# Will this change to a Trainium2 kernel pass its check?

The kernel runs 3 model parts in a row (loftr, citri, dsdec) on the 8 cores of one Trainium2 chip. It is written with Tile and Bass and kept as a source tree under src/, which a build step joins into one file. The check builds it, runs it in the instruction-level simulator with the race detector on, and compares the outputs with a reference. The source before the change passes.

## The change

~~~diff
--- a/src/dsdec/run.py
+++ b/src/dsdec/run.py
@@ -11,10 +11,12 @@
             cache.piece(k, s, i, engine, (), bank)
         warm.spin(k, 1, bank=4)
 def beside_sums(k):
-    with Section(k, "beside_sums", pe="ident lat3 b0 b1 " + k.rest.touches(20), act="latT b0", dve="latT b1") as s:
+    with Section(k, "beside_sums", pe="ident ones lat0 lat3 b0 b1 b3 b5 " + k.rest.touches(20), act="latT b0", dve="latT b1 b3") as s:
         for i, engine, bank in ((6, "act", 0), (7, "dve", 1)):
             cache.piece(k, s, i, engine, (), bank)
-        s.pe(k.rest.steps(20)[0])
+        k.rest.steps(20)
+        cache.piece(k, s, 1, "dve", (), 3)
+        warm.spin(k, 5, bank=5)
 def fill(k, *names):
     with Section(k, "fill_" + names[0], pool=" ".join(names)) as s:
         absorb.fill(k, s, *names)
--- a/src/loftr/mix.py
+++ b/src/loftr/mix.py
@@ -19,7 +19,7 @@
         wait(v, marks[t])
         marks[t] = s.dve(v.reciprocal(k["inv"][0:rows, n, :], k["inv"][0:rows, n, :]))
     return marks
-def run(k, s, ready):
+def run(k, s, ready, meanwhile):
     nc, v, done = k.nc, k.nc.vector, {}
     inverse = denominators(k, s, ready)
     for t, (first, rows, banks) in TILES.items():
@@ -35,6 +35,7 @@
             wait(v, done[t, half], inverse[t])
             out = k["mix" + t][0:rows, 256 * half:256 * half + 256].rearrange("p (h n) -> p h n", n=HEAD)
             done[t, half] = s.dve(v.tensor_tensor(out, num, inv, ALU.mult))
+    meanwhile()
     marks = []
     for half, bank in enumerate(TURN):
         ps = k.bank16(bank)[:, 0:2 * TOKENS].rearrange("p (c t) -> p c t", c=2)
--- a/src/loftr/run.py
+++ b/src/loftr/run.py
@@ -28,7 +28,7 @@
                  dve="vecs b_q1 qm qe qT b2 b3") as s:
         query.run(k, s)
         attn_out.start(k)
-        warm.spin(k, 6, bank=4)
+        warm.spin(k, 8, bank=4)
 def middle(k):
     with Section(k, "loftr_middle",
                  pe="land_state ident sx qT mixa mixb mixT pick bias1 x2na x2nb h2T hidT xT_lo xT_hi un perm lat0 lat1 ones vec_rows2 "
@@ -44,13 +44,12 @@
             for i in numbers:
                 pieces.append(cache.piece(k, s, i, "act", pieces[-1] if pieces else (), bank))
         warm.spin(k, 3, bank=6)
-        mixed = mix.run(k, s, state_in)
+        mixed = mix.run(k, s, state_in, lambda: warm.spin(k, 5, bank=4))
         def behind_output():
+            warm.spin(k, 3, bank=6)
             piece(0, bank=4)
-            warm.spin(k, 3, bank=6)
-            piece(1, bank=4)
             later = vectors.turn(k, s, vectors.SECOND, "vec_rows2", "vecs2", 2)
-            warm.spin(k, 3, bank=6)
+            warm.spin(k, 4, bank=6)
             return later
         h2, x2 = attn_out.run(k, s, mixed, behind_output)
         warm.spin(k, 2, bank=6)
~~~

## Review

The change moves one cache piece from loftr_middle to beside_sums and adds spins. What do the sections of src/dsdec/run.py declare and run before and after beside_sums?

~~~text
$ cat -n src/dsdec/run.py | sed -n '1,70p'
1	from src.citri import finish, pool
2	from src.common import warm
3	from src.common.names import ACT
4	from src.common.sync import Section
5	from src.dsdec import absorb, cache, context, ffn, fresh, merge, project, scores
6	ROTATIONS = (12, 0), (13, 3)
7	LATS = " ".join(f"lat{b}" for b in range(6))
8	def turn_behind_norm(k):
9	    with Section(k, "cache_b", pe="lat1 lat2 ident ones b4 b5 b6 b7", act="latT b7", dve="latT b5 b6") as s:
10	        for i, engine, bank in ((3, "dve", 6), (4, "act", 7), (5, "dve", 5)):
11	            cache.piece(k, s, i, engine, (), bank)
12	        warm.spin(k, 1, bank=4)
13	def beside_sums(k):
14	    with Section(k, "beside_sums", pe="ident lat3 b0 b1 " + k.rest.touches(20), act="latT b0", dve="latT b1") as s:
15	        for i, engine, bank in ((6, "act", 0), (7, "dve", 1)):
16	            cache.piece(k, s, i, engine, (), bank)
17	        s.pe(k.rest.steps(20)[0])
18	def fill(k, *names):
19	    with Section(k, "fill_" + names[0], pool=" ".join(names)) as s:
20	        absorb.fill(k, s, *names)
21	def query(k):
22	    with Section(k, "dsdec_query",
23	                 pe="land_ysum sel w_sq mean16 squeezed w_ex sqT ones ident hT1 w_qd0 w_qd1 w_kv qn ukT qnT qr xT_lo xT_hi "
24	                    "w_uk b0 b1 b3 b5 b6 b7 " + k.rest.touches(12),
25	                 act="vecs2 squeezed gate xdT sqT qnT msg_q ukT b0 b3 b5 b6",
26	                 dve="vecs2 mean16 gate half_ls gls y48 x48 y48s yg xdT hT1 small qn kvs turns qc qs qr msg_q b0 b1 b2 b3 b4 b5 b7",
27	                 pool="small half") as s:
28	        spare = iter((lambda: k.rest.steps(3), lambda: k.rest.steps(3),
29	                      lambda: (last.append(s.pe(k.rest.steps(6)[0])), cache.keys_up(k, s), warm.spin(k, 3, bank=6))))
30	        last = []
31	        gate = pool.run(k, s, lambda: next(spare)())
32	        projected = project.run(k, s, [lambda half=half: finish.kept(k, s, half, gate) for half in range(2)],
33	                                lambda: last.append(finish.scaled(k, s, last[0])))
34	        finish.turned_x(k, last[1])
35	        absorb.run(k, s, *projected)
36	def wait_for_queries(k):
37	    with Section(k, "dsdec_wait", pe="ident ones yg lat4 lat5 rot b0 b2 b3 b4 b5 b6 b7", act="latT b2 b6",
38	                 dve="xdT xsel latT b4 b7") as s:
39	        last = {"act": (), "dve": ()}
40	        def piece(i, engine):
41	            last[engine] = cache.piece(k, s, i, engine, last[engine], 6 if engine == "act" else 7)
42	        finish.own(k, s)
43	        for engine in ("act", "dve"):
44	            s.early((engine, s.count[engine]), "y1")
45	        for i, engine in ((8, "act"), (9, "dve"), (10, "act"), (11, "dve")):
46	            piece(i, engine)
47	        merge.residual(k, s)
48	        for i, bank in ROTATIONS:
49	            cache.turn(k, s, i, bank)
50	        warm.spin(k, 2, bank=5)
51	def score(k):
52	    with Section(k, "dsdec_score", pe="ones q32 qd latT rotT new newT rotn rotnT ident b1 b5 b6 b7",
53	                 act="land_q land_k junk q32 qd p small rotT b3 b5", pool="small half",
54	                 dve="land_q land_k q32 small turns kc ks rotn g_c new newT rotnT rotT dots owner spread b0 b1 b5 b6") as s:
55	        ready = scores.operands(k, s)
56	        turned = [cache.take(k, s, i, engine, bank) for (i, bank), engine in zip(ROTATIONS, ("dve", "act"))]
57	        new = fresh.normed(k, s)
58	        dense = scores.dense(k, s)
59	        warm.spin(k, 2, bank=7)
60	        for t in range(2):
61	            scores.past(k, t, ready[t])
62	        top = scores.top(k, s, scores.rotations(k, s, *turned))
63	        warm.spin(k, 1, bank=7)
64	        fresh_T = fresh.turned(k, s, *new)
65	        warm.spin(k, 1, bank=7)
66	        scores.softmax(k, s, top, scores.new(k, s, dense, fresh_T))
67	        warm.spin(k, 5, bank=7)
68	def attend(k):
69	    with Section(k, "dsdec_context", pe=f"ones p spread spreadT p32 new ctx ident {LATS} b0 b4 b5 b6",
70	                 act="spreadT primed half b5", dve="p32 ctx small msg_c b0 b4 b6") as s:
~~~

The lines show beside_sums running pieces 6 and 7 and placing a pe mark on what k.rest.steps(20)[0] returns; the change drops that mark. How does cache.piece use the bank, the lat tiles, latT and the marks?

~~~text
$ cat -n src/dsdec/cache.py | sed -n '1,80p'
1	from src.common.sync import wait
2	from src.dsdec.config import LATC, OWN_HEADS, PASTC, SEQS
3	BANK, KEYS = {"dve": 6, "act": 7}, (3, 5)
4	PIECES = [(b, c) for b in range(SEQS) for c in range(0, LATC, 2)] + [(0, LATC), (4, LATC)]
5	def blocks(k, i):
6	    b, c = PIECES[i]
7	    if c < LATC:
8	        at = [(n, 128 * (c + x)) for x in range(2) for n in range(PASTC)]
9	        return [k[f"lat{b}"][:, n, lo:lo + 128] for n, lo in at], k["latT"][:, b, c:c + 2, :].rearrange("p x e -> p (x e)")
10	    top = min(b + 4, SEQS)
11	    return ([k["rot"][:, j, 128 * m:128 * m + 128] for j in range(b, top) for m in range(2)],
12	            k["rotT"][:, b:top, :, :].rearrange("p j m e -> p (j m e)"))
13	def turn(k, s, i, bank, *last):
14	    sources, ps = blocks(k, i)[0], k.bank16(bank)
15	    wait(k.nc.tensor, *last)
16	    for n, source in enumerate(sources):
17	        m = k.nc.tensor.transpose(ps[:, 128 * n:128 * n + 128], source, k["ident"][:, :])
18	    return s.pe(m)
19	def take(k, s, i, engine, bank, *ready):
20	    sources, out = blocks(k, i)
21	    ps = k.bank16(bank)[:, 0:128 * len(sources)]
22	    wait(k.nc.scalar if engine == "act" else k.nc.vector, *ready)
23	    return s.act(k.nc.scalar.copy(out, ps)) if engine == "act" else s.dve(k.nc.vector.tensor_copy(out, ps))
24	def piece(k, s, i, engine, last=(), bank=None):
25	    bank = BANK[engine] if bank is None else bank
26	    return (take(k, s, i, engine, bank, turn(k, s, i, bank, *last)),)
27	def keys_up(k, s):
28	    nc = k.nc
29	    turned = [k.bank16(bank)[:, 0:512] for bank in KEYS]
30	    for h in range(OWN_HEADS):
31	        for c in range(LATC):
32	            m = nc.tensor.transpose(turned[h][:, 128 * c:128 * c + 128], k["w_uk"][:, c, h, :], k["ident"][:, :])
33	    wait(nc.scalar, s.pe(m))
34	    for h in range(OWN_HEADS):
35	        s.act(nc.scalar.copy(k["ukT"][:, h, :], turned[h]))
~~~

cache.piece writes its bank from the tensor engine and copies it out on act or dve after the turn's mark. How do Section, its counts, its tile touches and its end semaphores work in src/common/sync.py?

~~~text
$ cat -n src/common/sync.py | sed -n '1,80p'
1	ENGINES = ("pe", "act", "dve", "pool")
2	def lines(tc):
3	    return {e: tc.alloc_semaphore(f"line_{e}") for e in ENGINES}
4	class Section:
5	    def __init__(self, k, name, **uses):
6	        self.k, self.uses, self.done = k, uses, {}
7	        self.count, self.marks = dict.fromkeys(ENGINES, 0), 0
8	        self.guard = k.tc.tile_critical(name=name, done=self.done)
9	    def __enter__(self):
10	        self.guard.__enter__()
11	        return self
12	    def __exit__(self, *error):
13	        if error[0] is None:
14	            for e, names in self.uses.items():
15	                assert self.count[e], f"{e} has no mark"
16	                self.early((self.k.lines[e], self.count[e]), names)
17	            assert all(e in self.uses for e in ENGINES if self.count[e]), "an engine's tensors are not listed"
18	        return self.guard.__exit__(*error)
19	    def early(self, mark, names):
20	        mark = (self.k.lines.get(mark[0], mark[0]), mark[1]) if isinstance(mark[0], str) else mark
21	        self.done.setdefault(mark, []).extend(self.k[n][:] for n in names.split())
22	    def _mark(self, engine, inst):
23	        self.marks += 1
24	        inst.then_inc(self.k.lines[engine], self.marks - self.count[engine])
25	        self.count[engine] = self.marks
26	        return self.k.lines[engine], self.marks
27	    def pe(self, inst):
28	        return self._mark("pe", inst)
29	    def act(self, inst):
30	        return self._mark("act", inst)
31	    def dve(self, inst):
32	        return self._mark("dve", inst)
33	    def pool(self, inst):
34	        return self._mark("pool", inst)
35	def wait(engine, *marks):
36	    for sem, count in marks:
37	        engine.wait_ge(sem, count)
~~~

Section maps each listed tile to the engine's last mark at exit. Does warm.spin place a mark, and which bank and tile does it touch?

~~~text
$ grep -rnE . src/common/warm.py
1:def spin(k, count, bank=7):
2:    one = k["ones"][:, 0:1]
3:    for _ in range(count):
4:        k.nc.tensor.matmul(k.bank(bank), one.to_broadcast([128, 128]), one.to_broadcast([128, 512]), start=True, stop=True)
5:def prime(k, s, func):
6:    return s.act(k.nc.scalar.activation(k["primed"][:, :], k["half"][:, :], func))
~~~

Spin marks nothing and writes the full 512 columns. How does the run in src/loftr/run.py lay out its sections, and what did the pieces and spins of behind_output sit among?

~~~text
$ cat -n src/loftr/run.py | sed -n '1,80p'
1	from src.citri import conv, taps
2	from src.common import vectors, warm
3	from src.common.names import ACT
4	from src.common.sync import Section
5	from src.dsdec import cache
6	from src.loftr import attn_out, handover, keys, mix, mlp, norm_in, query, state
7	from src.loftr.config import SIDE
8	def front(k):
9	    with Section(k, "loftr_front",
10	                 pe="ones vec_rows tap_rows xna xnb hT ident pick bias w_k w_v ka kb vxa vxb b0 b1 b2 b3 b4 b5 b6 b7",
11	                 act="primed half hT vecs kma kea kmb keb vxa b1 b4 b6 b7",
12	                 dve="xa xb stats statsb stat_a stat_b xna xnb vecs hT kma kmb kea keb ka kb vxb b0 b1 b2 b3 b5 b7",
13	                 pool="stat_a stat_b half") as s:
14	        warm.prime(k, s, ACT.Exp)
15	        warm.spin(k, 13, bank=6)
16	        normed = norm_in.normed(k, s, k["xa"][:, :], k["xb"][0:SIDE, :], k["xna"][:, :], k["xnb"][0:SIDE, :])
17	        early = vectors.turn(k, s, vectors.FIRST, "vec_rows", "vecs", 7)
18	        warm.spin(k, 5, bank=6)
19	        ready = norm_in.first(k, s, *normed, early, lambda: warm.spin(k, 3, bank=6))
20	        keys.biases(k)
21	        warm.spin(k, 4, bank=6)
22	        keys.run(k, s, ready)
23	        s.early(("act", s.count["act"]), "part")
24	        s.early(("dve", s.count["dve"]), "part")
25	        s.early(vectors.turn(k, s, vectors.TAPS, "tap_rows", "taps", 5), "taps")
26	def queries(k):
27	    with Section(k, "loftr_query", pe="hT w_q ones xa xb ident pick bias1 b2 b3 b4 b5 b7", act="qm qe",
28	                 dve="vecs b_q1 qm qe qT b2 b3") as s:
29	        query.run(k, s)
30	        attn_out.start(k)
31	        warm.spin(k, 6, bank=4)
32	def middle(k):
33	    with Section(k, "loftr_middle",
34	                 pe="land_state ident sx qT mixa mixb mixT pick bias1 x2na x2nb h2T hidT xT_lo xT_hi un perm lat0 lat1 ones vec_rows2 "
35	                    "b0 b1 b2 b3",
36	                 act="primed half sx mixT x2a x2b h2T hidT xT_hi edges cstat un hTc vecs2 latT b0 b1 b2 b3",
37	                 dve="sx inv mixa mixb mixT stats statsb stat_a stat_b x2na x2nb h2T x2a x2b ident taps diag_a xT_lo edges "
38	                     "cstats cstat un hTc vecs2 b0 b1 b2 b3",
39	                 pool="stat_a stat_b cstat half xT_lo xT_hi x48s") as s:
40	        state_in = state.run(k, s)
41	        warm.prime(k, s, ACT.Gelu_apprx_tanh)
42	        pieces = []
43	        def piece(*numbers, bank=None):
44	            for i in numbers:
45	                pieces.append(cache.piece(k, s, i, "act", pieces[-1] if pieces else (), bank))
46	        warm.spin(k, 3, bank=6)
47	        mixed = mix.run(k, s, state_in)
48	        def behind_output():
49	            piece(0, bank=4)
50	            warm.spin(k, 3, bank=6)
51	            piece(1, bank=4)
52	            later = vectors.turn(k, s, vectors.SECOND, "vec_rows2", "vecs2", 2)
53	            warm.spin(k, 3, bank=6)
54	            return later
55	        h2, x2 = attn_out.run(k, s, mixed, behind_output)
56	        warm.spin(k, 2, bank=6)
57	        hidden = mlp.up(k, s, h2)
58	        diag = taps.by_dve(k, s, 0)
59	        y = {("a", 0): mlp.down(k, s, "a", 0, hidden), ("b", 0): mlp.down(k, s, "b", 0, ready=[x2]), ("a", 1): mlp.down(k, s, "a", 1)}
60	        _, low = handover.run(k, s, 0, y["a", 0], y["b", 0])
61	        y["b", 1] = mlp.down(k, s, "b", 1)
62	        s.early(("pe", s.count["pe"]), "w_o w_mup w_mdown")
63	        conv.convolve(k, s, 0, low, diag)
64	        turned, high = handover.run(k, s, 1, y["a", 1], y["b", 1])
65	        for half, ready in enumerate((low, high)):
66	            handover.kept(k, s, half, ready)
67	        first = conv.convolve(k, s, 1)
68	        s.early(first, "diag_a")
69	        conv.convolve(k, s, 2, high)
70	        last = conv.convolve(k, s, 3)
71	        s.early(last, "diag_b b4 b5 b6 b7")
72	        piece(2, bank=3)
73	        warm.spin(k, 5, bank=4)
74	        normed = conv.normed(k, s, first, last)
75	        for mark in (y["b", 1], high):
76	            s.early(mark, "b4 b5")
77	        for mark in normed:
78	            s.early(mark, "b6 b7")
79	        conv.turned(k, s, *normed)
80	        for mark in (turned, y["b", 1]):
~~~

Which banks do mix.run's transposes, products and denominators use before and after the place of the new meanwhile call?

~~~text
$ cat -n src/loftr/mix.py | sed -n '1,60p'
1	from src.common.names import ALU
2	from src.common.sync import wait
3	from src.loftr.config import CHUNKS, HEAD, ROWS, SIDE, TOKENS
4	TILES = {"a": (0, ROWS, (0, 1)), "b": (ROWS, SIDE, (2, 3))}
5	DEN, AT, TURN = 4, 480, (6, 0)
6	def denominators(k, s, ready):
7	    nc, v, marks = k.nc, k.nc.vector, {}
8	    wait(nc.tensor, *ready)
9	    for n, (t, (first, rows, _)) in enumerate(TILES.items()):
10	        for c in range(CHUNKS):
11	            at = AT + 8 * n + 2 * c
12	            m = nc.tensor.matmul(k.bank(DEN)[0:rows, at:at + 2], k["qT"][:, c, first:first + rows],
13	                                 k["sx"][:, c, HEAD::HEAD + 1], start=True, stop=True)
14	        marks[t] = s.pe(m)
15	    wait(v, marks["b"])
16	    for n, (t, (_, rows, _)) in enumerate(TILES.items()):
17	        marks[t] = s.dve(v.tensor_scalar(k["inv"][0:rows, n, :], k.bank(DEN)[0:rows, AT + 8 * n:AT + 8 * n + 8], 1e-6, None, ALU.add))
18	    for n, (t, (_, rows, _)) in enumerate(TILES.items()):
19	        wait(v, marks[t])
20	        marks[t] = s.dve(v.reciprocal(k["inv"][0:rows, n, :], k["inv"][0:rows, n, :]))
21	    return marks
22	def run(k, s, ready):
23	    nc, v, done = k.nc, k.nc.vector, {}
24	    inverse = denominators(k, s, ready)
25	    for t, (first, rows, banks) in TILES.items():
26	        for c in range(CHUNKS):
27	            m = nc.tensor.matmul(k.bank(banks[c // 2])[0:rows, 130 * (c % 2):130 * (c % 2) + 130], k["qT"][:, c, first:first + rows],
28	                                 k["sx"][:, c, :], start=True, stop=True)
29	            if c % 2:
30	                done[t, c // 2] = s.pe(m)
31	    for half in range(2):
32	        for n, (t, (_, rows, banks)) in enumerate(TILES.items()):
33	            num = k.bank(banks[half])[0:rows, 0:260].rearrange("p (h n) -> p h n", n=HEAD + 1)[:, :, 0:HEAD]
34	            inv = k["inv"][0:rows, n, 4 * half:4 * half + 4].unsqueeze(2).to_broadcast([rows, 4, HEAD])
35	            wait(v, done[t, half], inverse[t])
36	            out = k["mix" + t][0:rows, 256 * half:256 * half + 256].rearrange("p (h n) -> p h n", n=HEAD)
37	            done[t, half] = s.dve(v.tensor_tensor(out, num, inv, ALU.mult))
38	    marks = []
39	    for half, bank in enumerate(TURN):
40	        ps = k.bank16(bank)[:, 0:2 * TOKENS].rearrange("p (c t) -> p c t", c=2)
41	        wait(nc.tensor, done["a", half], done["b", half])
42	        for c in range(2):
43	            cols = slice(256 * half + 128 * c, 256 * half + 128 * c + 128)
44	            nc.tensor.transpose(ps[:, c, 0:ROWS], k["mixa"][:, cols], k["ident"][:, :])
45	            m = nc.tensor.transpose(ps[:, c, ROWS:TOKENS], k["mixb"][0:SIDE, cols], k["ident"][0:SIDE, 0:SIDE])
46	        m, out = s.pe(m), k["mixT"][:, 2 * half:2 * half + 2, :]
47	        wait(nc.scalar if half else v, m)
48	        marks.append(s.act(nc.scalar.copy(out, ps)) if half else s.dve(v.tensor_copy(out, ps)))
49	    return marks
~~~

mix.run's denominators in bank 4, columns 480 up, are read by dve, and meanwhile stands before the first tensor wait after denominators. That bank 4 read is an open hazard. In src/loftr/attn_out.py, where are banks 4 and 5 written and read by start and run, around behind_output?

~~~text
$ cat -n src/loftr/attn_out.py | sed -n '1,60p'
1	from src.common.matmul import chain
2	from src.common.sync import wait
3	from src.common.vectors import add_bias
4	from src.loftr import norm_in
5	from src.loftr.config import CHUNKS, ROWS, SIDE
6	TILES = {"a": (0, ROWS), "b": (ROWS, SIDE)}
7	BANKS = {"a": 7, "b": 5}
8	def start(k):
9	    nc = k.nc
10	    for t, (_, rows) in TILES.items():
11	        out = k.bank(BANKS[t])[0:rows, :]
12	        add_bias(k, out, "loftr_b_o", rows=rows)
13	        nc.tensor.matmul(out, k["ident"][0:rows, 0:rows], k["x" + t][0:rows, :], start=False, stop=False)
14	def run(k, s, mixed, meanwhile):
15	    nc, done = k.nc, {}
16	    for t, (first, rows) in TILES.items():
17	        out = k.bank(BANKS[t])[0:rows, :]
18	        for half in range(2):
19	            wait(nc.tensor, *([mixed[half]] if t == "a" else ()))
20	            terms = [(k["mixT"][:, c, first:first + rows], k["w_o"][:, c, :]) for c in range(CHUNKS)][2 * half:2 * half + 2]
21	            m = chain(k, out, terms, start=False, stop=half == 1)
22	        done[t] = s.pe(m)
23	    a, b = norm_in.normed(k, s, k.bank(BANKS["a"]), k.bank(BANKS["b"])[0:SIDE, :], k["x2na"][:, :], k["x2nb"][0:SIDE, :],
24	                          (done["a"],), (done["b"],))
25	    late = meanwhile()
26	    for engine in (nc.scalar, nc.vector):
27	        wait(engine, late)
28	    h2 = norm_in.turned(k, s, k["x2na"], k["x2nb"], k["h2T"], "loftr_g_m", "loftr_b_m", (0, 1), a, b)
29	    for t, (_, rows) in TILES.items():
30	        m = add_bias(k, k.bank(BANKS[t])[0:rows, :], "loftr_b_mdown", rows=rows, start=False)
31	    wait(nc.scalar, s.pe(m))
32	    for t, (_, rows) in TILES.items():
33	        m = s.act(nc.scalar.copy(k["x2" + t][0:rows, :], k.bank(BANKS[t])[0:rows, :]))
34	    return h2, m
~~~

Line 19 of attn_out.py makes the tensor engine wait for both mixed copies before behind_output. Which lines of the libraries hold the race checker?

~~~text
$ grep -rnE '[Rr]ace.?detect|happens.before|vector.clock|detect_race|DataRace' lib/concourse
(library or docs, not printed)
~~~

The library grep named lib/concourse/race_detector.pyi. What does that stub say of unordered accesses and of how order is established?

~~~text
$ cat -n lib/concourse/race_detector.pyi | sed -n '1,80p'
(library or docs, not printed)
~~~

By the stub, PsumBankConflict stands for two engines that reach the same PSUM bank and 32-partition quadrant without an order between them, a read counting too and shared bytes not being needed; it also covers matmuls of different row tiles that write the same bank and quadrant. Does Tile insert any waits inside a tile_critical section?

~~~text
$ grep -rnE tile_critical docs/trainium-docs/programming-models/02-tile.md
(library or docs, not printed)
~~~

In src/loftr/mlp.py, which waits stand before the next writes of bank 4 after piece 0's copy on act?

~~~text
$ cat -n src/loftr/mlp.py | sed -n '1,50p'
1	from src.common.matmul import chain
2	from src.common.names import ACT, ALU
3	from src.common.sync import wait
4	from src.common.vectors import of
5	from src.loftr.attn_out import TILES
6	from src.loftr.config import CHUNKS, HIDDEN, TOKENS
7	UP = (2, 3, 6, 0)
8	DOWN = {("a", 0): 1, ("b", 0): 4, ("a", 1): 5, ("b", 1): 7}
9	def up(k, s, ready):
10	    nc, marks = k.nc, []
11	    wait(nc.tensor, *ready)
12	    for i in range(HIDDEN):
13	        out = k.bank(UP[i // 2])[:, 0:2 * TOKENS].rearrange("p (c t) -> p c t", c=2)
14	        m = chain(k, out[:, i % 2, :], [(k["w_mup"][:, j, 128 * i:128 * i + 128], k["h2T"][:, j, :]) for j in range(CHUNKS)],
15	                  shared=True)
16	        if i % 2:
17	            wait(nc.scalar, s.pe(m))
18	            for h in (i - 1, i):
19	                marks.append(s.act(nc.scalar.activation(k["hidT"][:, h, :], out[:, h % 2, :], ACT.Gelu_apprx_tanh,
20	                                                        bias=of(k, "loftr_b_mup", h))))
21	    return marks
22	def down(k, s, t, half, hidden=(), ready=()):
23	    nc, (first, rows) = k.nc, TILES[t]
24	    out, cols = k.bank(DOWN[t, half])[0:rows, 0:256], slice(256 * half, 256 * half + 256)
25	    wait(nc.tensor, *ready)
26	    for i in range(HIDDEN):
27	        wait(nc.tensor, *hidden[i:i + 1])
28	        m = nc.tensor.matmul(out, k["hidT"][:, i, first:first + rows], k["w_mdown"][:, i, cols], start=i == 0,
29	                             stop=i == HIDDEN - 1)
30	    wait(nc.vector, s.pe(m))
31	    return s.dve(nc.vector.tensor_tensor(k["y0" + t][0:rows, cols], out, k["x2" + t][0:rows, cols], ALU.add))
~~~

mlp.down waits for act marks laid after piece 0's copy before it writes bank 4 again. The docs grep pointed to 02-tile.md line 118. What does that line say of waits between two instructions of one critical body?

~~~text
$ cat -n docs/trainium-docs/programming-models/02-tile.md | sed -n '116,165p'
(library or docs, not printed)
~~~

By line 118 of 02-tile.md, Tile puts no wait of its own between two instructions of one critical body. Bank 4 in mix.run weighs most: dve reads columns 480 to 495 at line 17, while the spin writes columns 0 to 511 with no tensor wait between. Does the detector report it?

## Verdict

1. The change moves piece 1 to beside_sums and adds five bank 4 spins in mix.run before the TURN loop.
2. Bank 4: DEN is 4. The tensor engine writes the denominators (mix.py lines 9-14), and dve reads them at lines 15-17. The products (lines 25-30) contain no tensor wait. The first tensor wait after denominators is line 41, on done marks that dve sets after that read. Before the change, piece 0 wrote bank 4 behind that wait. The spin now precedes it. warm.py line 4 writes 128 partitions and 512 columns, so it covers columns 480-495. Tile puts no wait between two instructions of one body, and the detector has PsumBankConflict for two engines that reach the same bank and 32-partition quadrant without an order between them. This should fire.
3. Bank 6 in behind_output: attn_out.py line 19 makes the tensor engine wait for both mixed copies first. That hazard is closed.
4. Bank 4 after piece 0: mlp.py line 25 waits for act marks made after its copy. That hazard is closed.
5. Step 2 decides: a data race.

Forecast: data race.

## The check

~~~text
tile_stack_loftr_citri_dsdec.py: 49 modules, 1805 lines
E   concourse.bass_interp.WorkerRaceCondition: Worker process crashed during simulation: 1 (exit code 1), 2 (exit code 1), 3 (exit code 1), 4 (exit code 1), 5 (exit code 1), 6 (exit code 1), 7 (exit code 1), 8 (exit code 1)
E   Worker 1 raised bass_rust.PsumBankConflict: PSUM bank conflict (core 0): PE WRITE(bank4) and the earlier DVE READ(bank4) both use PSUM bank 4, partitions 0-31, and nothing orders them: the earlier instruction is DVE instruction #35 and engine PE is only synchronized with DVE instructions through #33. Two engines may not access one 2048-byte PSUM bank within the same 32-partition quadrant at the same time, reads included and whether or not their bytes overlap (here partitions 0-41 on DVE and 0-127 on PE): the bank is one single-ported RAM per partition and the hardware does not arbitrate. On trn2 the NEFF runs to completion and NRT reports TRAINIUM_NC_ERROR_TYPE_PSUM_COLLISION (NRT_EXEC_COMPLETED_WITH_ERR, code 1004), a colliding read can return corrupted data and a colliding Activation or DVE write is mostly dropped; measured for every pairing of a PE write, an Activation read or write and a DVE read or write in one block, clean across quadrants and across banks. Order the two with a semaphore wait, or put them on different banks. (neuron-cc's scheduler fences such pairs, in a pa
E   Prior Instruction I-689 : DVE TensorScalarPtr out=[dt.float32@timed_kernel/inv_137_set+8:[[16, 42], [1, 8]]] in=[dt.float32@bank4_set+488:[[512, 42], [1, 8]], 0.000001] op0=AluOpType.add reverse0=False op1=AluOpType.bypass reverse1=False apply_transpose=False is_tensor_scalar_addr=False is_scalar_tensor_tensor=False is_tensor_tensor_scan=False negate_second_output=False  update:S[line_dve]++1 layer=timed_kernel
E   Current Instruction I-714 :  PE Matmult out=[dt.float32@bank4_set:[[512, 128], [1, 512]]] in=[dt.bfloat16@timed_kernel/ones_102_set:[[2, 128], [0, 512]], dt.bfloat16@timed_kernel/ones_102_set:[[2, 128], [0, 128]]] start_tensor_calc=True stop_tensor_calc=True tile_size=(128, 128) tile_position=(0, 0)  layer=timed_kernel
E   Prior READ AP: PhysicalAccessPattern(ap=[[512, 42], [1, 8]], offset=488, dtype=dt.float32, dynamic_ap_info=None, memref='bank4', memsetref='bank4_set', shape_register=None, bass_ap=None)
E   Current WRITE AP: PhysicalAccessPattern(ap=[[512, 128], [1, 512]], offset=0, dtype=dt.float32, dynamic_ap_info=None, memref='bank4', memsetref='bank4_set', shape_register=None, bass_ap=None)
E   Prior Instruction Traceback:
E     File "test_sim_stack_loftr_citri_dsdec.py", line 1161, in test_tile_stack_loftr_citri_dsdec
E       _rtest()
E     File "test_sim_stack_loftr_citri_dsdec.py", line 867, in test_tile_stack_loftr_citri_dsdec
E       _ret = tile_stack_loftr_citri_dsdec_kernel(tc, ins, outs)
E     File "src/main.py:18, in tile_stack_loftr_citri_dsdec_kernel
E       schedule__run(common_kernel__Kernel(tc, ins, outs, schedule__slots(), schedule__ORDER))
E     File "src/schedule.py:43, in schedule__run
E       schedule__first_layers(k)
E     File "src/schedule.py:60, in schedule__first_layers
E       loftr_run__middle(k)
E     File "src/loftr/run.py:47, in loftr_run__middle
E       mixed = loftr_mix__run(k, s, state_in, lambda: common_warm__spin(k, 5, bank=4))
E     File "src/loftr/mix.py:24, in loftr_mix__run
E       inverse = loftr_mix__denominators(k, s, ready)
E     File "src/loftr/mix.py:17, in loftr_mix__denominators
E       marks[t] = s.dve(v.tensor_scalar(k["inv"][0:rows, n, :], k.bank(loftr_mix__DEN)[0:rows, loftr_mix__AT + 8 * n:loftr_mix__AT + 8 * n + 8], 1e-6, None, common_names__ALU.add))
E   Current Instruction Traceback:
E     File "test_sim_stack_loftr_citri_dsdec.py", line 1161, in test_tile_stack_loftr_citri_dsdec
E       _rtest()
E     File "test_sim_stack_loftr_citri_dsdec.py", line 867, in test_tile_stack_loftr_citri_dsdec
E       _ret = tile_stack_loftr_citri_dsdec_kernel(tc, ins, outs)
E     File "src/main.py:18, in tile_stack_loftr_citri_dsdec_kernel
E       schedule__run(common_kernel__Kernel(tc, ins, outs, schedule__slots(), schedule__ORDER))
E     File "src/schedule.py:43, in schedule__run
E       schedule__first_layers(k)
E     File "src/schedule.py:60, in schedule__first_layers
E       loftr_run__middle(k)
E     File "src/loftr/run.py:47, in loftr_run__middle
E       mixed = loftr_mix__run(k, s, state_in, lambda: common_warm__spin(k, 5, bank=4))
E     File "src/loftr/mix.py:38, in loftr_mix__run
E       meanwhile()
E     File "src/loftr/run.py:47, in <lambda>
E       mixed = loftr_mix__run(k, s, state_in, lambda: common_warm__spin(k, 5, bank=4))
E     File "src/common/warm.py:4, in common_warm__spin
E       k.nc.tensor.matmul(k.bank(bank), one.to_broadcast([128, 128]), one.to_broadcast([128, 512]), start=True, stop=True)
E   (The other workers' errors are in this exception's `raised`, and on stderr.)
1 failed
~~~

## Finding the cause

The output confirms the hazard on bank 4: the spin of src/common/warm.py at line 4 is reported against the dve read of mix.py line 17, synchronized through instruction 33 against 35. Bank 6 is spun at line 46 of src/loftr/run.py ahead of mix and first written there by the TURN transposes. Does the check pass with the new spin on bank 6?

The message names a PE matmul write of bank 4, partitions 0-127, and the earlier DVE read of bank 4 at offset 488, with PE synchronized through DVE instruction 33 while the read is instruction 35. The read is the second tensor_scalar of mix.py line 17, for tile b, on the denominators that lines 12-13 write. After them the tensor engine issues the products of lines 25-30 without a wait on dve, and then meanwhile() at line 38, whose spin (warm.py line 4) rewrites all 512 columns. The first later wait, on the dve done marks in the TURN loop, comes after the spin. The change set this off in src/loftr/run.py line 47 by choosing bank=4. Bank 6 is spun earlier in the section, and within mix.run the tensor engine writes it next, in the first TURN transposes.

~~~diff
--- a/src/loftr/run.py
+++ b/src/loftr/run.py
@@ -44,7 +44,7 @@
             for i in numbers:
                 pieces.append(cache.piece(k, s, i, "act", pieces[-1] if pieces else (), bank))
         warm.spin(k, 3, bank=6)
-        mixed = mix.run(k, s, state_in, lambda: warm.spin(k, 5, bank=4))
+        mixed = mix.run(k, s, state_in, lambda: warm.spin(k, 5, bank=6))
         def behind_output():
             warm.spin(k, 3, bank=6)
             piece(0, bank=4)
~~~

The check likely passes: the five spins then write bank 6, which in state.run and mix.run no act or dve instruction touches until the first TURN transposes, issued behind them on the same engine. The remaining risk is the unread convolution ahead of piece 2.

~~~text
tile_stack_loftr_citri_dsdec.py: 49 modules, 1805 lines
Relative error of output 0 in the simulator: 2.714e-03
Relative error of output 1 in the simulator: 3.267e-03
Relative error of output 2 in the simulator: 4.612e-03
1 passed
~~~

## Why

In src/loftr/mix.py, dve reads the denominators from PSUM bank 4 at line 17. The change placed `meanwhile()` ahead of the TURN loop, and src/loftr/run.py line 47 gave it a spin on bank 4, which writes all 512 columns. The tensor engine issues that spin after the products of lines 25-30 with no wait on dve in between; the TURN loop's wait on dve's done marks comes later. The first run raised PsumBankConflict on this pair: PE was synchronized with DVE instructions through #33, while the read was #35. With the spin moved to bank 6 as the one edit, the check passed.

In these runs, the spin's write of bank 4 ahead of that wait failed, while piece 0's write of bank 4 behind it held, before the change and in the version that passed.

Read before the verdict: src/dsdec/run.py:1-70, src/dsdec/cache.py:1-80, src/common/sync.py:1-80, src/loftr/run.py:1-80, src/loftr/mix.py:1-60, src/loftr/attn_out.py:1-60, lib/concourse/race_detector.pyi:1-80, src/loftr/mlp.py:1-50, docs/trainium-docs/programming-models/02-tile.md:116-165.
